# Will this change to a Trainium2 kernel pass its check?

The kernel runs 3 model parts in a row (bitnet, griffin, tinyllama) on the 8 cores of one Trainium2 chip. It is written with Tile and Bass and kept as a source tree under src/, which a build step joins into one file. The check builds it, runs it in the instruction-level simulator with the race detector on, and compares the outputs with a reference. The source before the change passes.

## The change

~~~diff
--- a/src/bitnet/attend.py
+++ b/src/bitnet/attend.py
@@ -69,7 +69,7 @@
         us[i].mix()
         if i % 3 == 2:
             g = i // 3
-            k.marks["mix"] = k.ex.gather(mix_landing(k, g), whole(k, "b_mix", g))
+            k.marks["mix"] = k.ex.gather(mix_landing(k, g), whole(k, "b_mix", g), tracked=g == 2)
     def score(i):
         us[i].score()
         if i % 3 == 2 and i < 8:
--- a/src/bitnet/out.py
+++ b/src/bitnet/out.py
@@ -15,7 +15,7 @@
         nc.vector.tensor_tensor(x2[j], ps[:], res[j], ALU.add)
         nc.vector.tensor_scalar(x2g[j], x2[j], k.cols.col("b_gm", j), None, ALU.mult)
         if j == 2:
-            k.marks[f"x2_{g}"] = k.ex.gather(x2_landing(k, g), whole(k, "b_x2g", g))
+            k.marks[f"x2_{g}"] = k.ex.gather(x2_landing(k, g), whole(k, "b_x2g", g), tracked=g == 1)
         nc.scalar.activation(sq[j], x2[j], ACT.Square)
         if j == 0:
             between()
--- a/src/bitnet/plan.py
+++ b/src/bitnet/plan.py
@@ -8,7 +8,7 @@
     Item("b_wkv", (P, 2, CHUNKS, KV_OWN), BF, LOAD, B_KV),
     Item("b_ga", (CHUNKS // RUN, RUN * P), BF, LOAD, B_IN),
     Item("b_ga32", (P, CHUNKS), F32, LOAD, B_IN),
-    Item("b_kvrow", (P, 3, 2, KV_OWN), BF, B_KV, B_Q),
+    Item("b_kvrow", (P, 3, 2, KV_OWN), BF, B_KV, B_ATTN),
     Item("b_kvall", (P, 3, 2, 640), BF, B_Q, B_Q),
     Item("b_kv", (P, 3, 2, 2, P), BF, B_Q, B_ATTN),
     Item("b_xown", (P, 2, 256), BF, LOAD, B_ATTN),
@@ -44,7 +44,7 @@
     Item("b_p", (P, T), BF, B_ATTN, B_ATTN, 6),
     Item("b_pT", (P, 3, P), BF, B_ATTN, B_ATTN, 3),
     Item("b_soft", (P, 4), F32, B_ATTN, B_ATTN, 6),
-    Item("b_mix", (P, OWN), BF, B_ATTN, B_OUT),
+    Item("b_mix", (P, OWN), BF, B_ATTN, B_UP),
     Item("b_mixh", (P, CHUNKS, HALF_T), BF, B_OUT, B_OUT),
     *(Item(f"b_hidh{g}", (P, FF_BLOCKS, CORES, n // 2), BF, B_DOWN, G_OUT if g == 2 else B_DOWN) for g, (_, n) in enumerate(TOKENS)),
     *(Item(f"b_hidth{g}", (FF_TAIL, CORES, n // 2), BF, B_DOWN, G_OUT if g == 2 else B_DOWN) for g, (_, n) in enumerate(TOKENS)),
--- a/src/common/exchange.py
+++ b/src/common/exchange.py
@@ -1,30 +1,46 @@
 from src.common.arena import Item
 from src.common.dims import BF, CORES, F32, GROUPS, P
 from src.common.stages import LAST, LOAD
-SENDS = 40
+SENDS, PERIODS = 40, 10
 BUFFERS = {"ex_a": (P, 9216, BF), "ex_b": (P, 9216, BF), "ex_t": (48, 2560, BF), "ex_p0": (CORES, 320, F32), "ex_p1": (CORES, 512, F32)}
 ITEMS = [Item(n, (p, c), t, LOAD, LAST) for n, (p, c, t) in BUFFERS.items()]
 class Exchange:
     def __init__(self, tc, stack, arena):
         self.tc, self.scope, self.ar = tc, stack, arena
         self.bufs = [arena.sb(n)[:] for n in BUFFERS]
+        self.sources, self.count, self.before = [], 0, None
     def claim(self, buf):
         self.bufs.append(buf)
     def open(self):
-        self.cc = self.scope.enter_context(self.tc.collective(replica_groups=GROUPS, shared_outs=self.bufs, sems=SENDS))
-        self.free = list(self.cc.sems)
+        self.cc = self.scope.enter_context(self.tc.collective(replica_groups=GROUPS, shared_outs=self.bufs, sems=SENDS + PERIODS))
+        self.free, self.slots = list(self.cc.sems[:SENDS]), list(self.cc.sems[SENDS:])
+        self.slot = self.slots.pop(0)
     def view(self, name, width, at=0, rows=None):
         buf = self.ar.sb(name)
         n = buf.shape[0] if rows is None else rows
         return buf[:n, at : at + CORES * width].rearrange("p (r f) -> p r f", r=CORES)
-    def _send(self, every, mine, **pattern):
-        sem = self.free.pop(0)
-        inc = self.cc.remote_dma_broadcast_einops(every, mine, remote_sem=sem, **pattern)
+    def _send(self, every, mine, tracked=False, **pattern):
+        sem, local = self.free.pop(0), None if tracked else self.slot
+        inc = self.cc.remote_dma_broadcast_einops(every, mine, remote_sem=sem, local_sem=local, **pattern)
         sent = self.cc.last_trigger
+        if not tracked:
+            self.count += self.tc.nc.gpsimd.remote_dma_broadcast_local_sem_inc
+            self.sources.append(mine)
         self.cc.wait_inc(sem, inc, acquire=[every])
         return sent
-    def gather(self, every, mine):
-        return self._send(every, mine, repeat="R p f -> S p R f")
+    def _settle(self, period):
+        slot, count, sources = period
+        self.cc.wait_inc(slot, count, acquire_for_writing=sources, block_collective=True)
+    def period(self):
+        if self.before:
+            self._settle(self.before)
+        self.before = (self.slot, self.count, self.sources)
+        self.slot, self.count, self.sources = self.slots.pop(0), 0, []
+    def close(self):
+        self._settle(self.before)
+        self._settle((self.slot, self.count, self.sources))
+    def gather(self, every, mine, tracked=False):
+        return self._send(every, mine, tracked, repeat="R p f -> S p R f")
     def scatter(self, every, mine):
         return self._send(every, mine, rearrange="R p S f -> S p R f")
     def stack(self, every, mine):
--- a/src/griffin/out.py
+++ b/src/griffin/out.py
@@ -14,7 +14,7 @@
         nc.vector.scalar_tensor_tensor(x2, ps[:], k.cols.col("g_b_o", j), y[j], ALU.add, ALU.add)
         nc.vector.tensor_scalar(mine[:, at], x2, k.cols.col("g_g_m", j), None, ALU.mult)
         if j == 1:
-            k.marks[f"x2b_{h}"] = k.ex.gather(enter.landing(k, h), mine)
+            k.marks[f"x2b_{h}"] = k.ex.gather(enter.landing(k, h), mine, tracked=h == 1)
         nc.scalar.activation(sq[j], x2, ACT.Square)
     blocks = [(ar.sb("g_wo"), j) for j in range(2)]
     sums(k, f"g_out{h}", blocks, landed(gates.landing(k, h)), leave)
--- a/src/griffin/plan.py
+++ b/src/griffin/plan.py
@@ -14,7 +14,7 @@
     Item("g_col", (P, 32), F32, B_UP, G_DOWN),
     Item("g_xg", (P, OWN), BF, B_UP, G_PROJ),
     Item("g_sq", (P, OWN), BF, B_UP, G_OUT),
-    Item("g_part", (1, 2 * T), F32, B_UP, G_UP),
+    Item("g_part", (1, 2 * T), F32, B_UP, G_DOWN),
     Item("g_rstd", (P, T), F32, G_PROJ, G_PROJ),
     Item("g_rstd0", (P, TH), F32, G_UP, G_UP),
     Item("g_rstd1", (P, TH), F32, G_UP, G_UP),
@@ -26,11 +26,11 @@
     Item("g_ub", (P, OWN), BF, G_PROJ, G_GATE),
     Item("g_gate", (P, 6, TH), F32, G_GATE, G_GATE, 4),
     Item("g_trail", (P, 2, T), F32, G_GATE, G_GATE),
-    Item("g_mix", (P, OWN), BF, G_GATE, G_OUT),
+    Item("g_mix", (P, OWN), BF, G_GATE, G_UP),
     Item("g_x2", (P, OWN), F32, G_OUT, G_DOWN),
-    Item("g_x2g", (P, OWN), BF, G_OUT, G_UP),
-    Item("g_part0", (P, CORES, OWN_H), BF, G_UP, G_DOWN),
-    Item("g_part1", (P, CORES, OWN_H), BF, G_UP, G_DOWN),
+    Item("g_x2g", (P, OWN), BF, G_OUT, G_DOWN),
+    Item("g_part0", (P, CORES, OWN_H), BF, G_UP, T_OUT),
+    Item("g_part1", (P, CORES, OWN_H), BF, G_UP, T_OUT),
     Item("g_hid0", (P, FF_BLOCKS * TH), BF, G_UP, G_DOWN),
     Item("g_hid1", (P, FF_BLOCKS * TH), BF, G_UP, G_DOWN),
     Item("g_y", (P, OWN), BF, G_DOWN, T_OUT),
--- a/src/schedule.py
+++ b/src/schedule.py
@@ -43,6 +43,7 @@
 def first_projections(k):
     for g in range(3):
         qkv.kv(k, g)
+    k.ex.period()
     k.read_index(k.nc.scalar)
     norm_in.turn_rope(k)
     norm_in.rope_tables(k)
@@ -57,6 +58,9 @@
         qkv.turn_keys(k, g)
     heads[2][2]()
 def bitnet(k):
+    def last_squares():
+        out.squares(k, 2)
+        k.ex.period()
     def first_norm():
         out.rstd_sum(k, 0)
         up.pack_tails(k, 1)
@@ -69,18 +73,20 @@
     norm_in.rstd(k)
     first_projections(k)
     attend.run(k, {1: lambda: None, 2: lambda: qkv.turn_keys(k, 2)})
+    k.ex.period()
     norm_in.residual(k)
     k.cols.turn("rows1", "b_s")
     k.nc.gpsimd.memset(k.ar.sb("b_wgut")[:], 0.0)
     out.run(k)
     k.stream.run("b_wgu1", "b_wgu2", after="mix")
-    k.stream.run("b_wd", "b_wdt", "b_wdx", "b_wdtx", after="x2_0")
+    k.stream.run("b_wd", "b_wdt", "b_wdx", "b_wdtx", after="x2_1")
     up.pack_tails(k, 0)
-    up.by_chunk(k, 0, {1: lambda: out.squares(k, 2), 7: first_norm, 13: first_spread})
+    up.by_chunk(k, 0, {1: last_squares, 7: first_norm, 13: first_spread})
     k.cols.turn("rows", "b_s")
     g_tables(k)
     k.stream.run("g_wu", "g_wy", "g_wr", "g_wi")
     up.group(k, 1)
+    k.ex.period()
     out.rstd_sum(k, 2)
     weave = Weave()
     weave.add(up.pieces(k, 2, early=True))
@@ -91,6 +97,7 @@
             out.rstd_spread(k, 2)
             weave.fill(2)
         enter.squares(k, h)
+    k.ex.period()
     k.nc.scalar.preload_act_table(ACT.Gelu_apprx_tanh)
     return weave
 def griffin(k, weave):
@@ -99,29 +106,33 @@
     proj.run(k, 1)
     k.nc.scalar.preload_act_table(ACT.Exp)
     weave.fill(1)
+    k.ex.period()
     k.stream.run("g_wo")
     for h in range(2):
         gates.run(k, h)
+    k.ex.period()
     t_tables(k)
-    k.stream.run("g_wd", after="g_1")
     weave.add(down.pieces(k, 2))
     for h in range(2):
         g_out.run(k, h)
         weave.fill(2)
-    k.stream.run("t_k", "t_wk1", "t_wv", "t_wq", "t_v", after="x2b_1")
+    k.stream.run("g_wd", "t_k", "t_wk1", "t_wv", "t_wq", "t_v", after="x2b_1")
     down.rows(k)
     for h in range(2):
         g_up.run(k, h)
+        if h == 0:
+            k.ex.period()
         if h == 1:
             down.send(k)
         g_down.project(k, h)
+    k.ex.period()
     t_load.double_keys(k)
     g_down.collect(k, 0, lambda k, j: None)
     g_down.rows(k, 0)
     cache.turn_keys(k, range(6))
     g_down.collect(k, 1, t_enter.ready)
     cache.turn_keys(k, range(6, 12))
-    k.stream.run("t_wo", after="y1")
+    k.stream.run("t_wo")
     k.sinks[0].store(k.outs[0])
     k.nc.scalar.preload_act_table(ACT.Exp)
 def tinyllama(k):
@@ -133,6 +144,7 @@
     t_attend.run(k)
     t_out.send_mix(k)
     t_out.project(k)
+    k.ex.close()
     t_out.finish(k)
 def run(k):
     with k.tc.manual_schedule():
--- a/src/tinyllama/plan.py
+++ b/src/tinyllama/plan.py
@@ -15,9 +15,9 @@
     Item("t_maskn", (P, 2, NB), BF, G_GATE, T_ATTN),
     Item("t_mask4", (P, 4), F32, G_GATE, T_ATTN),
     Item("t_mask16", (P, 16), F32, G_GATE, G_GATE),
-    Item("t_xg", (P, 2, B), BF, G_DOWN, T_QKV),
+    Item("t_xg", (P, 2, B), BF, G_DOWN, T_OUT),
     Item("t_sq", (P, 2 * B), BF, G_DOWN, T_QKV),
-    Item("t_part", (1, B), F32, G_DOWN, T_QKV),
+    Item("t_part", (1, B), F32, G_DOWN, T_OUT),
     Item("t_mine", (CORES, NB), F32, T_QKV, T_QKV),
     Item("t_x", (P, CHUNKS, NB), BF, T_QKV, T_QKV),
     Item("t_stat", (P, 8), F32, T_QKV, T_ATTN),
~~~

## Review

The diff rewrites the Exchange class so that most sends share a local semaphore per period and release their sources only when a later period or close() settles them. How do the rest of src/common/exchange.py's methods send?

~~~text
$ cat -n src/common/exchange.py | sed -n '1,70p'
1	from src.common.arena import Item
2	from src.common.dims import BF, CORES, F32, GROUPS, P
3	from src.common.stages import LAST, LOAD
4	SENDS = 40
5	BUFFERS = {"ex_a": (P, 9216, BF), "ex_b": (P, 9216, BF), "ex_t": (48, 2560, BF), "ex_p0": (CORES, 320, F32), "ex_p1": (CORES, 512, F32)}
6	ITEMS = [Item(n, (p, c), t, LOAD, LAST) for n, (p, c, t) in BUFFERS.items()]
7	class Exchange:
8	    def __init__(self, tc, stack, arena):
9	        self.tc, self.scope, self.ar = tc, stack, arena
10	        self.bufs = [arena.sb(n)[:] for n in BUFFERS]
11	    def claim(self, buf):
12	        self.bufs.append(buf)
13	    def open(self):
14	        self.cc = self.scope.enter_context(self.tc.collective(replica_groups=GROUPS, shared_outs=self.bufs, sems=SENDS))
15	        self.free = list(self.cc.sems)
16	    def view(self, name, width, at=0, rows=None):
17	        buf = self.ar.sb(name)
18	        n = buf.shape[0] if rows is None else rows
19	        return buf[:n, at : at + CORES * width].rearrange("p (r f) -> p r f", r=CORES)
20	    def _send(self, every, mine, **pattern):
21	        sem = self.free.pop(0)
22	        inc = self.cc.remote_dma_broadcast_einops(every, mine, remote_sem=sem, **pattern)
23	        sent = self.cc.last_trigger
24	        self.cc.wait_inc(sem, inc, acquire=[every])
25	        return sent
26	    def gather(self, every, mine):
27	        return self._send(every, mine, repeat="R p f -> S p R f")
28	    def scatter(self, every, mine):
29	        return self._send(every, mine, rearrange="R p S f -> S p R f")
30	    def stack(self, every, mine):
31	        return self._send(every, mine, repeat="R p f -> S (R p) f")
~~~

The file shows that gather, scatter and stack all go through _send, with one semaphore per send; it does not show the source tiles. Which sends exist, by the callers of these methods, and which streams wait on a mark?

~~~text
$ grep -rnE '\.(gather|scatter|stack)\(|marks|stream\.run|\.claim\(|ex\.open|last_trigger' src
src/griffin/gates.py:39:        k.marks[f"g_{h}"] = k.ex.gather(landing(k, h), mine)
src/griffin/down.py:16:    k.marks[f"y1_{h}"] = k.ex.scatter(landing(k, h), mine[:])
src/griffin/proj.py:46:    k.marks[f"u_{h}"] = k.ex.gather(u_landing(k, h), mine)
src/griffin/enter.py:12:    k.marks[f"y0_{h}"] = k.ex.gather(landing(k, h), mine)
src/griffin/enter.py:18:    k.ex.stack(ar.sb("ex_p1")[:, tokens(h)], part)
src/griffin/out.py:17:            k.marks[f"x2b_{h}"] = k.ex.gather(enter.landing(k, h), mine)
src/griffin/out.py:23:    k.ex.stack(ar.sb("ex_p0")[:, tokens(h)], part)
src/schedule.py:23:    stream.run(*(f"b_x{b}_{i}" for i in range(2) for b in range(3)), "b_wkv")
src/schedule.py:29:    stream.run("b_wqx", "b_wq", "b_rope", "b_wo", "b_wox", "b_wgu0", "b_xown", "b_xownb", "b_xext")
src/schedule.py:76:    k.stream.run("b_wgu1", "b_wgu2", after="mix")
src/schedule.py:77:    k.stream.run("b_wd", "b_wdt", "b_wdx", "b_wdtx", after="x2_0")
src/schedule.py:82:    k.stream.run("g_wu", "g_wy", "g_wr", "g_wi")
src/schedule.py:87:    k.stream.run("g_wm", "g_wg")
src/schedule.py:102:    k.stream.run("g_wo")
src/schedule.py:106:    k.stream.run("g_wd", after="g_1")
src/schedule.py:111:    k.stream.run("t_k", "t_wk1", "t_wv", "t_wq", "t_v", after="x2b_1")
src/schedule.py:124:    k.stream.run("t_wo", after="y1")
src/common/rank0.py:15:        k.ex.claim(self.rows[:, :])
src/common/rank0.py:33:                wait_for(k.tc, copy, k.marks[after], "the exchange goes first")
src/common/kit.py:22:        self.marks = {}
src/common/kit.py:24:        self.ex.open()
src/common/stream.py:31:            wait_for(tc, section, self.k.marks[after], "the exchange goes first")
src/common/exchange.py:23:        sent = self.cc.last_trigger
src/tinyllama/enter.py:12:        k.marks["y1"] = k.ex.gather(k.ex.view("ex_b", 2 * B), ar.sb("t_xg")[:].rearrange("p j b -> p (j b)"))
src/tinyllama/enter.py:15:        k.ex.stack(ar.sb("ex_p1")[:, :B], ar.sb("t_part")[:])
src/tinyllama/out.py:7:    k.ex.gather(k.ex.view("ex_b", 4 * NB, MIX_AT), k.ar.sb("t_mixT")[:].rearrange("p m b -> p (m b)"))
src/tinyllama/out.py:18:    k.ex.gather(k.ex.view("ex_b", 2 * B, OUT_AT), y[:].rearrange("p j b -> p (j b)"))
src/bitnet/up.py:56:    k.marks[f"hid_{g}"] = k.ex.gather(hid_landing(k, g), k.ar.sb(f"b_hid{g}")[:])
src/bitnet/up.py:61:    k.ex.gather(tail_landing(k, g), out[:])
src/bitnet/attend.py:72:            k.marks["mix"] = k.ex.gather(mix_landing(k, g), whole(k, "b_mix", g))
src/bitnet/qkv.py:11:    k.marks["kv"] = k.ex.gather(kv_landing(k, g), own.rearrange("p s n -> p (s n)"))
src/bitnet/out.py:18:            k.marks[f"x2_{g}"] = k.ex.gather(x2_landing(k, g), whole(k, "b_x2g", g))
src/bitnet/out.py:32:    k.ex.stack(ar.sb("ex_p0")[:, span(g)], out)
~~~

The grep lists seventeen gather, scatter or stack call lines and stream.run lines that name mix, x2_0, g_1, x2b_1 and y1; all five also stand in the diff's hunks. In what order do the calls and streams of bitnet run in src/schedule.py, where the diff inserts period()?

~~~text
$ cat -n src/schedule.py | sed -n '14,93p'
14	from src.tinyllama import out as t_out
15	from src.tinyllama import qkv as t_qkv
16	def start(k):
17	    nc, stream = k.nc, k.stream
18	    load.gains_in(k)
19	    nc.scalar.preload_act_table(ACT.Exp)
20	    k.read_index(nc.vector)
21	    consts.make(nc, k.ar)
22	    load.clear(k)
23	    stream.run(*(f"b_x{b}_{i}" for i in range(2) for b in range(3)), "b_wkv")
24	    k.read_index(nc.sync, nc.gpsimd)
25	    consts.warm(nc, k.ar, "warm7", 9)
26	    norm_in.gains(k)
27	    consts.warm(nc, k.ar, "warm7", 9)
28	    stream.fine = True
29	    stream.run("b_wqx", "b_wq", "b_rope", "b_wo", "b_wox", "b_wgu0", "b_xown", "b_xownb", "b_xext")
30	    load.gains(k)
31	    g_load.columns(k)
32	    t_load.columns(k)
33	    k.cols.load("rows", "rows")
34	    attend.masks(k)
35	def g_tables(k):
36	    rates.columns(k)
37	    proj.zero_pad(k)
38	    proj.tap_matrices(k)
39	def t_tables(k):
40	    tables.rotation(k)
41	    tables.masks(k)
42	    tables.zero_queries(k)
43	def first_projections(k):
44	    for g in range(3):
45	        qkv.kv(k, g)
46	    k.read_index(k.nc.scalar)
47	    norm_in.turn_rope(k)
48	    norm_in.rope_tables(k)
49	    heads = [qkv.queries(k, j) for j in (2, 0, 1)]
50	    for i, (sums, products, _) in enumerate(heads):
51	        sums()
52	        products()
53	        if i:
54	            heads[i - 1][2]()
55	        qkv.pick(k, i)
56	    for g in range(2):
57	        qkv.turn_keys(k, g)
58	    heads[2][2]()
59	def bitnet(k):
60	    def first_norm():
61	        out.rstd_sum(k, 0)
62	        up.pack_tails(k, 1)
63	    def first_spread():
64	        out.rstd_spread(k, 0)
65	        up.pack_tails(k, 2)
66	    start(k)
67	    norm_in.stats(k)
68	    norm_in.turn_x(k)
69	    norm_in.rstd(k)
70	    first_projections(k)
71	    attend.run(k, {1: lambda: None, 2: lambda: qkv.turn_keys(k, 2)})
72	    norm_in.residual(k)
73	    k.cols.turn("rows1", "b_s")
74	    k.nc.gpsimd.memset(k.ar.sb("b_wgut")[:], 0.0)
75	    out.run(k)
76	    k.stream.run("b_wgu1", "b_wgu2", after="mix")
77	    k.stream.run("b_wd", "b_wdt", "b_wdx", "b_wdtx", after="x2_0")
78	    up.pack_tails(k, 0)
79	    up.by_chunk(k, 0, {1: lambda: out.squares(k, 2), 7: first_norm, 13: first_spread})
80	    k.cols.turn("rows", "b_s")
81	    g_tables(k)
82	    k.stream.run("g_wu", "g_wy", "g_wr", "g_wi")
83	    up.group(k, 1)
84	    out.rstd_sum(k, 2)
85	    weave = Weave()
86	    weave.add(up.pieces(k, 2, early=True))
87	    k.stream.run("g_wm", "g_wg")
88	    for h in range(2):
89	        down.group(k, h, lambda: enter.ready(k, h))
90	        if h == 0:
91	            out.rstd_spread(k, 2)
92	            weave.fill(2)
93	        enter.squares(k, h)
~~~

The same grep points to src/common/stream.py line 31, where a mark named by after is waited for. What does a streamed weight wait for besides that mark, and on which queue does it go?

~~~text
$ cat -n src/common/stream.py | sed -n '1,60p'
1	from src.common.dims import row_bytes
2	from src.common.order import wait_for
3	RING = {"big": 10, "small": 1, "rows": 2}
4	LIMIT, MANY = 256 * 1024, 4
5	def cut(out, in_):
6	    if len(out.shape) < 3:
7	        return [(out, in_)]
8	    n, step = out.shape[1], out.shape[0] * row_bytes((1, *out.shape[2:]), out.dtype)
9	    if step > LIMIT and len(out.shape) == 3:
10	        width = out.shape[2] * LIMIT // step
11	        spans = [slice(a, min(a + width, out.shape[2])) for a in range(0, out.shape[2], width)]
12	        return [(out[:, i : i + 1, at], in_[:, i : i + 1, at]) for i in range(n) for at in spans]
13	    many = max(1, min(LIMIT // step, MANY))
14	    return [(out[:, a : min(a + many, n)], in_[:, a : min(a + many, n)]) for a in range(0, n, many)]
15	class Stream:
16	    def __init__(self, k, loads):
17	        self.k, self.loads, self.fine = k, loads, False
18	        self.sems = {q: [k.tc.alloc_semaphore(f"{q}{i}", fresh=True) for i in range(n)] for q, n in RING.items()}
19	        self.turn = dict.fromkeys(RING, 0)
20	    def run(self, *items, after=None, queue="big"):
21	        for item in items:
22	            self._load(item, after, queue)
23	            after = None
24	    def _load(self, item, after, queue):
25	        tc, tile = self.k.tc, self.k.ar.sb(item)
26	        pieces = self.loads[item](self.k, tile)
27	        if self.fine:
28	            pieces = [piece for pair in pieces for piece in cut(*pair)]
29	        section = self.issue(tile, pieces, queue)
30	        if after is not None:
31	            wait_for(tc, section, self.k.marks[after], "the exchange goes first")
32	    def issue(self, tile, pieces, queue):
33	        tc = self.k.tc
34	        engine = tc.nc.scalar if queue == "small" else tc.nc.sync
35	        sem = self.sems[queue][self.turn[queue] % RING[queue]]
36	        self.turn[queue] += 1
37	        with tc.tile_critical(done={(sem, 16 * len(pieces)): [tile[:]]}) as section:
38	            for out, in_ in pieces:
39	                engine.dma_start(out=out, in_=in_).then_inc(sem, 16)
40	        return section
~~~

Lines 20-40 of stream.py show one done-section per item, on nc.sync for the default queue, with the mark as an added wait for the first item, and schedule.py lines 14-93 show the order of calls in bitnet around the period() calls inserted there. Candidate hazards: a source tile's bytes handed on before its period settles, a sync load stuck behind a late settle, a shared local semaphore met by another period, a mark whose send changed meaning. How does src/common/arena.py, named through Item in the plan hunks, place tiles?

~~~text
$ cat -n src/common/arena.py | sed -n '1,70p'
1	from dataclasses import dataclass
2	from src.common.dims import row_bytes
3	SBUF_BYTES = 206 * 1024
4	BANK_BYTES = 2048
5	BANKS = 8
6	ALIGN = 64
7	@dataclass(frozen=True)
8	class Item:
9	    name: str
10	    shape: tuple
11	    dtype: object
12	    first: int
13	    last: int
14	    copies: int = 1
15	    def one(self):
16	        return -(-row_bytes(self.shape, self.dtype) // ALIGN) * ALIGN
17	    def bytes(self):
18	        return self.one() * self.copies
19	def pack(items):
20	    placed, offsets = [], {}
21	    for it in sorted(items, key=lambda i: (-i.bytes(), i.first, i.name)):
22	        live = sorted((o, o + n) for o, n, a, b in placed if a <= it.last and it.first <= b)
23	        at = 0
24	        for lo, hi in live:
25	            if lo - at >= it.bytes():
26	                break
27	            at = max(at, hi)
28	        assert at + it.bytes() <= SBUF_BYTES, f"arena: no room for {it.name} at {at}, {it.bytes()} bytes"
29	        assert it.name not in offsets, f"arena: {it.name} is listed twice"
30	        offsets[it.name] = at
31	        placed.append((at, it.bytes(), it.first, it.last))
32	    return offsets
33	class Arena:
34	    def __init__(self, tc, stack, items, banks):
35	        self.items = {it.name: it for it in items}
36	        self.offsets = pack(items)
37	        self.pool = stack.enter_context(tc.sbuf_pool(name="arena", bufs=1))
38	        self.banks = stack.enter_context(tc.psum_pool(name="banks", bufs=1))
39	        self.plan = banks
40	        self.tiles, self.turn, self.made = {}, {}, 0
41	    def _tile(self, it, copy):
42	        self.made += 1
43	        tag = f"{it.name}_{self.made}"
44	        return self.pool.tile(list(it.shape), it.dtype, name=tag, tag=tag, offset=self.offsets[it.name] + copy * it.one())
45	    def sb(self, name):
46	        if name not in self.tiles:
47	            self.tiles[name] = self._tile(self.items[name], 0)
48	        return self.tiles[name]
49	    def next(self, name):
50	        it = self.items[name]
51	        n = self.turn.get(name, 0)
52	        self.turn[name] = n + 1
53	        return self._tile(it, n % it.copies)
54	    def bank(self, name, i, shape, dtype):
55	        k = self.plan[name][i % len(self.plan[name])]
56	        assert k * BANK_BYTES + row_bytes(shape, dtype) <= BANKS * BANK_BYTES, shape
57	        self.made += 1
58	        tag = f"bank{k}_{self.made}"
59	        return self.banks.tile(list(shape), dtype, name=tag, tag=tag, offset=k * BANK_BYTES)
~~~

The diff edits the plan in src/bitnet/plan.py for b_kvrow and b_mix. Which stage ranges do the sources b_x2g, b_hid, b_hidt, the square parts and the streamed bitnet weights have, and could a source's range end before the period that holds its send settles?

~~~text
$ cat -n src/bitnet/plan.py | sed -n '1,75p'
1	from src.bitnet.config import CHUNKS, D, FF_BLOCKS, FF_OWN, FF_TAIL, HALF_T, KV_OWN, OWN, PIECES, RUN, T, TOKENS
2	from src.common.arena import Item
3	from src.common.dims import BF, CORES, F32, P
4	from src.common.stages import B_ATTN, B_DOWN, B_IN, B_KV, B_OUT, B_Q, B_UP, G_OUT, G_PROJ, LOAD, T_OUT
5	ITEMS = [
6	    *(Item(f"b_x{b}_{i}", (m, s.stop - s.start), BF, LOAD, B_IN) for b, (_, m) in enumerate(TOKENS) for i, s in enumerate(PIECES)),
7	    Item("b_junk", (P, 3, D), BF, B_IN, B_IN),
8	    Item("b_wkv", (P, 2, CHUNKS, KV_OWN), BF, LOAD, B_KV),
9	    Item("b_ga", (CHUNKS // RUN, RUN * P), BF, LOAD, B_IN),
10	    Item("b_ga32", (P, CHUNKS), F32, LOAD, B_IN),
11	    Item("b_kvrow", (P, 3, 2, KV_OWN), BF, B_KV, B_Q),
12	    Item("b_kvall", (P, 3, 2, 640), BF, B_Q, B_Q),
13	    Item("b_kv", (P, 3, 2, 2, P), BF, B_Q, B_ATTN),
14	    Item("b_xown", (P, 2, 256), BF, LOAD, B_ATTN),
15	    Item("b_xownb", (64, 256), BF, LOAD, B_ATTN),
16	    Item("b_xext", (64, 3, P), BF, LOAD, B_ATTN),
17	    Item("b_xT", (P, CHUNKS, T), BF, B_IN, B_ATTN),
18	    Item("b_xres", (P, OWN), F32, B_IN, B_OUT),
19	    Item("b_stat", (P, 16), F32, LOAD, B_DOWN),
20	    Item("b_rope", (P, 2, 3, 64), BF, LOAD, B_Q),
21	    Item("b_rstd", (P, T), F32, B_IN, B_Q),
22	    Item("b_cosq", (P, T), F32, B_IN, B_ATTN),
23	    Item("b_sinq", (P, T), F32, B_IN, B_ATTN),
24	    Item("b_turn", (P, T), BF, B_Q, B_ATTN, 6),
25	    Item("b_wq", (P, CHUNKS, 256), BF, LOAD, B_Q),
26	    Item("b_wqx", (P, CHUNKS, P), BF, LOAD, B_ATTN),
27	    Item("b_wo", (P, CHUNKS, 256), BF, LOAD, B_OUT),
28	    Item("b_wox", (P, CHUNKS, P), BF, LOAD, B_OUT),
29	    Item("b_wgu0", (P, 8, 2 * FF_OWN), BF, LOAD, G_PROJ),
30	    Item("b_wgu1", (P, 8, 2 * FF_OWN), BF, LOAD, G_PROJ),
31	    Item("b_wgu2", (P, 4, 2 * FF_OWN), BF, LOAD, G_PROJ),
32	    Item("b_wgut", (P, CHUNKS, P), BF, B_ATTN, G_PROJ),
33	    Item("b_wd", (P, CORES, FF_BLOCKS, 256), BF, B_Q, G_OUT),
34	    Item("b_wdx", (P, CORES, FF_BLOCKS, P), BF, B_OUT, G_OUT),
35	    Item("b_wdt", (FF_TAIL, CORES, 256), BF, B_Q, G_OUT),
36	    Item("b_wdtx", (FF_TAIL, CORES, P), BF, B_OUT, G_OUT),
37	    Item("b_krot", (P, 3, 2, P), BF, B_Q, B_Q),
38	    Item("b_ktmp", (P, 3, 4, 2, 64), BF, B_Q, B_Q),
39	    Item("b_kT", (P, 2, T), BF, B_Q, B_ATTN),
40	    Item("b_qT", (P, 2, T), BF, B_Q, B_ATTN),
41	    Item("b_qx", (P, HALF_T), BF, B_Q, B_ATTN),
42	    Item("b_masks", (64, 2, 192), BF, LOAD, B_IN),
43	    Item("b_maskx", (64, 192), BF, LOAD, B_ATTN),
44	    Item("b_p", (P, T), BF, B_ATTN, B_ATTN, 6),
45	    Item("b_pT", (P, 3, P), BF, B_ATTN, B_ATTN, 3),
46	    Item("b_soft", (P, 4), F32, B_ATTN, B_ATTN, 6),
47	    Item("b_mix", (P, OWN), BF, B_ATTN, B_OUT),
48	    Item("b_mixh", (P, CHUNKS, HALF_T), BF, B_OUT, B_OUT),
49	    *(Item(f"b_hidh{g}", (P, FF_BLOCKS, CORES, n // 2), BF, B_DOWN, G_OUT if g == 2 else B_DOWN) for g, (_, n) in enumerate(TOKENS)),
50	    *(Item(f"b_hidth{g}", (FF_TAIL, CORES, n // 2), BF, B_DOWN, G_OUT if g == 2 else B_DOWN) for g, (_, n) in enumerate(TOKENS)),
51	    Item("b_x2", (P, OWN), F32, B_OUT, G_OUT),
52	    Item("b_x2g", (P, OWN), BF, B_OUT, B_UP),
53	    Item("b_sq", (P, OWN), BF, B_OUT, B_UP),
54	    Item("b_part", (1, T), F32, B_OUT, B_UP),
55	    *(Item(f"b_rstd2_{g}", (P, n), F32, B_UP, G_PROJ if g == 2 else B_UP) for g, (_, n) in enumerate(TOKENS)),
56	    Item("b_act", (P, 3, P), F32, B_UP, G_PROJ, 3),
57	    *(Item(f"b_hid{g}", (P, FF_BLOCKS * n), BF, B_UP, G_OUT if g == 2 else B_DOWN) for g, (_, n) in enumerate(TOKENS)),
58	    *(Item(f"b_hidt{g}", (FF_TAIL, n), BF, B_UP, G_OUT if g == 2 else B_DOWN) for g, (_, n) in enumerate(TOKENS)),
59	    Item("b_y", (P, OWN), BF, B_UP, G_OUT),
60	    Item("b_yrow", (P, 3, 256), BF, B_DOWN, T_OUT),
61	    Item("b_yrowx", (64, 3, P), BF, B_DOWN, T_OUT),
62	]
63	BANKS = {
64	    "b_x": (0, 1, 2, 3), "b_stat": (4,), "b_tables": (5, 6), "b_kv": (7, 0, 1), "b_q": (2, 3, 7),
65	    "b_s": (0, 1), "b_turn": (2, 3), "b_mix": (4,),
66	    "b_out": (6, 7, 5), "b_up": (0, 1, 2, 3, 6, 7), "b_tail": (5,), "b_down": (6, 7, 4),
67	    "b_up2": (0, 1, 6, 7, 2, 3), "b_down2": (0, 7, 4), "b_rows": (4, 5),
68	}
~~~

The earlier grep pointed to src/common/rank0.py line 33, which waits for a mark, and line 15, which claims a buffer. Where does it take its mark from, and are its sends handled outside _send?

~~~text
$ cat -n src/common/rank0.py | sed -n '1,50p'
1	from concourse import mybir
2	from concourse.libnrt import PhysicalAddress, fabric_of
3	from src.common.dims import BF, CORES
4	from src.common.order import wait_for
5	NODE = 128
6	FABRIC = fabric_of("TRN2")
7	def _places():
8	    return {pa.to_logical(): pa for pa in map(PhysicalAddress.from_phys, range(NODE))}
9	def _mask(a, b):
10	    return FABRIC.reachable_engines(a.rid, a.se_id, b.rid, b.se_id)
11	class RowSink:
12	    def __init__(self, k, name, shape):
13	        self.k, self.places, self.sent = k, _places(), 0
14	        self.rows = k.nc.dram_tensor(name, list(shape), BF)
15	        k.ex.claim(self.rows[:, :])
16	    def send(self, pieces):
17	        self.sem = self.k.ex.free.pop(0)
18	        tc, cc = self.k.tc, self.k.ex.cc
19	        for arm in tc.SwitchCoreId([mybir.EngineType.Pool], n=NODE):
20	            rank = arm.logical % CORES
21	            to = self.places[arm.logical - rank]
22	            todo = pieces(rank, self.rows)
23	            for out, in_ in todo:
24	                cc.remote_dma(out, in_, remote_sem=self.sem, pid=to.pnc, routing_id=to.rid, dma_engine_mask=_mask(arm.pa, to))
25	        self.sent = len(todo)
26	    def store(self, out, after=None):
27	        k, to = self.k, self.places[0]
28	        total = self.sent * sum(_mask(self.places[r], to).bit_count() for r in range(CORES))
29	        with k.tc.If(k.core(k.nc.sync).id < 1):
30	            k.ex.cc.wait_inc(self.sem, total, acquire=[self.rows[:, :]])
31	            copy = k.nc.sync.dma_start(out=out[:, :], in_=self.rows[:, :])
32	            if after is not None:
33	                wait_for(k.tc, copy, k.marks[after], "the exchange goes first")
~~~

arena.py lines 19-32 give offsets by stage ranges, with bytes shared only between items whose ranges do not meet; rank0.py line 33 takes a mark from a caller not yet seen. In bitnet/plan.py b_x2g and b_part end at B_UP. Which first stages do the griffin weights and sources have that are streamed before a settle?

~~~text
$ cat -n src/griffin/plan.py | sed -n '1,60p'
1	from src.common.arena import Item
2	from src.common.dims import BF, CORES, F32, P
3	from src.common.stages import B_DOWN, B_UP, G_DOWN, G_GATE, G_OUT, G_PROJ, G_UP, T_OUT
4	from src.griffin.config import CHUNKS, D, FF_BLOCKS, FF_OWN, OWN, OWN_H, T, TAPS, TH
5	ITEMS = [
6	    Item("g_wu", (P, CHUNKS, 256), BF, B_UP, G_PROJ),
7	    Item("g_wy", (P, CHUNKS, 256), BF, B_UP, G_PROJ),
8	    Item("g_wr", (P, CHUNKS, 256), BF, B_UP, G_GATE),
9	    Item("g_wi", (P, CHUNKS, 256), BF, B_UP, G_GATE),
10	    Item("g_wo", (P, CHUNKS, 256), BF, G_GATE, G_OUT),
11	    Item("g_wg", (P, CHUNKS, FF_OWN), BF, B_DOWN, G_UP),
12	    Item("g_wm", (P, CHUNKS, FF_OWN), BF, B_DOWN, G_UP),
13	    Item("g_wd", (P, FF_BLOCKS, D), BF, G_OUT, G_DOWN),
14	    Item("g_col", (P, 32), F32, B_UP, G_DOWN),
15	    Item("g_xg", (P, OWN), BF, B_UP, G_PROJ),
16	    Item("g_sq", (P, OWN), BF, B_UP, G_OUT),
17	    Item("g_part", (1, 2 * T), F32, B_UP, G_UP),
18	    Item("g_rstd", (P, T), F32, G_PROJ, G_PROJ),
19	    Item("g_rstd0", (P, TH), F32, G_UP, G_UP),
20	    Item("g_rstd1", (P, TH), F32, G_UP, G_UP),
21	    Item("g_diag", (P, TAPS, 2, P), BF, B_UP, G_PROJ),
22	    Item("g_pad", (P, 2, T + TAPS - 1), BF, B_UP, G_PROJ),
23	    Item("g_tmp", (P, TH), F32, G_PROJ, G_UP, 8),
24	    Item("g_side", (P, 2, T), F32, G_PROJ, G_GATE),
25	    Item("g_u", (P, 2, T), F32, G_PROJ, G_GATE),
26	    Item("g_ub", (P, OWN), BF, G_PROJ, G_GATE),
27	    Item("g_gate", (P, 6, TH), F32, G_GATE, G_GATE, 4),
28	    Item("g_trail", (P, 2, T), F32, G_GATE, G_GATE),
29	    Item("g_mix", (P, OWN), BF, G_GATE, G_OUT),
30	    Item("g_x2", (P, OWN), F32, G_OUT, G_DOWN),
31	    Item("g_x2g", (P, OWN), BF, G_OUT, G_UP),
32	    Item("g_part0", (P, CORES, OWN_H), BF, G_UP, G_DOWN),
33	    Item("g_part1", (P, CORES, OWN_H), BF, G_UP, G_DOWN),
34	    Item("g_hid0", (P, FF_BLOCKS * TH), BF, G_UP, G_DOWN),
35	    Item("g_hid1", (P, FF_BLOCKS * TH), BF, G_UP, G_DOWN),
36	    Item("g_y", (P, OWN), BF, G_DOWN, T_OUT),
37	    Item("g_yrow", (P, 2, 256), BF, G_DOWN, T_OUT),
38	]
39	BANKS = {
40	    "g_stat": (5,), "g_conv": (5, 1), "g_proj0": (0, 1, 2, 3), "g_proj1": (4, 6, 7, 0),
41	    "g_gates0": (0, 1, 6, 7), "g_gates1": (2, 3, 4, 0), "g_out0": (1, 6), "g_out1": (2, 3),
42	    "g_up0": (0, 1, 2, 3), "g_up1": (4, 6, 7, 0), "g_down0": (1, 2), "g_down1": (3, 5), "g_sum": (0, 4, 6, 7), "g_rows": (4,),
43	}
~~~

The plan import line and the tinyllama hunk name stages: in what order do they stand, and do t_k, t_wk1, t_wv, t_wq or t_v begin in a stage after g_mix's new last stage G_UP or g_x2g's G_DOWN?

~~~text
$ grep -rnE '^ *\*?\(?Item\("t_|^ *"?[A-Z_, ]+ = .*range|LAST|^[A-Z_]+ *= *[0-9]|\.store\(|stage' src
src/main.py:10:from src.common.stages import LAST
src/main.py:33:        arena = Arena(tc, stack, consts.items(LAST) + EXCHANGE + BITNET + GRIFFIN + TINYLLAMA, {**WARM, **b_banks, **g_banks, **t_banks})
src/griffin/config.py:4:OWN = 2 * T
src/griffin/config.py:5:OWN_H = 2 * TH
src/griffin/config.py:6:EPS = 1e-6
src/griffin/config.py:7:TAPS = 4
src/griffin/config.py:8:RATE = 8.0
src/griffin/config.py:9:FF_OWN = 512
src/griffin/plan.py:3:from src.common.stages import B_DOWN, B_UP, G_DOWN, G_GATE, G_OUT, G_PROJ, G_UP, T_OUT
src/schedule.py:125:    k.sinks[0].store(k.outs[0])
src/schedule.py:132:    k.sinks[1].store(k.outs[1])
src/common/stages.py:1:LOAD, B_IN, B_KV, B_Q, B_ATTN, B_OUT, B_UP, B_DOWN, G_PROJ, G_GATE, G_OUT, G_UP, G_DOWN, T_QKV, T_ATTN, T_OUT = range(16)
src/common/stages.py:2:LAST = T_OUT
src/common/rank0.py:5:NODE = 128
src/common/arena.py:3:SBUF_BYTES = 206 * 1024
src/common/arena.py:4:BANK_BYTES = 2048
src/common/arena.py:5:BANKS = 8
src/common/arena.py:6:ALIGN = 64
src/common/dims.py:2:CORES = 8
src/common/dims.py:3:GROUPS = [list(range(CORES))]
src/common/dims.py:4:P = 128
src/common/consts.py:3:from src.common.stages import B_ATTN, B_UP, LOAD
src/common/exchange.py:3:from src.common.stages import LAST, LOAD
src/common/exchange.py:4:SENDS = 40
src/common/exchange.py:6:ITEMS = [Item(n, (p, c), t, LOAD, LAST) for n, (p, c, t) in BUFFERS.items()]
src/tinyllama/config.py:9:SCALE = 0.125
src/tinyllama/config.py:10:EPS = 1e-6
src/tinyllama/config.py:11:FIRST = 256 - B
src/tinyllama/plan.py:3:from src.common.stages import G_DOWN, G_GATE, G_UP, T_ATTN, T_OUT, T_QKV
src/tinyllama/plan.py:6:    Item("t_k", (P, NB, SC * E), BF, G_UP, G_DOWN),
src/tinyllama/plan.py:7:    Item("t_kT", (P, PAIRS, S), BF, G_DOWN, T_ATTN),
src/tinyllama/plan.py:8:    Item("t_v", (P, NB, SC * E), BF, G_UP, T_ATTN),
src/tinyllama/plan.py:9:    Item("t_wq", (P, CHUNKS, G * E), BF, G_UP, T_QKV),
src/tinyllama/plan.py:10:    Item("t_wk", (P, CHUNKS, 2 * E), BF, G_UP, T_QKV),
src/tinyllama/plan.py:11:    Item("t_wk1", (P, CHUNKS, E), BF, G_UP, T_QKV),
src/tinyllama/plan.py:12:    Item("t_wv", (P, CHUNKS, E), BF, G_UP, T_QKV),
src/tinyllama/plan.py:13:    Item("t_rot", (P, 2, E), BF, G_GATE, T_QKV),
src/tinyllama/plan.py:14:    Item("t_rot32", (P, 3, 2, E), F32, G_GATE, G_GATE),
src/tinyllama/plan.py:15:    Item("t_maskn", (P, 2, NB), BF, G_GATE, T_ATTN),
src/tinyllama/plan.py:16:    Item("t_mask4", (P, 4), F32, G_GATE, T_ATTN),
(72 lines in all)
~~~

stages.py orders the stages; t_k, t_v and t_wq begin at G_UP, g_wm and g_wg at B_DOWN; the t_mixT row was cut off. Open hazards: b_hidh0 over b_x2g or b_part before their settle, a final source sent after close(), local_sem handling, room. Where are b_hidh and the last sends written, and what ranges have t_mixT and t_wo?

~~~text
$ grep -rnE 'b_hidh|b_hidth|def (finish|project|send_mix|send|rows|halves|group|rows|pieces|by_chunk)\(|Item\("t_(m|y|w|q|o)|OUT_AT|b_part|g_part|"b_kvrow|"t_y' src
src/griffin/down.py:7:def project(k, h):
src/griffin/down.py:9:    hid, mine = ar.sb(f"g_hid{h}"), ar.sb(f"g_part{h}")
src/griffin/down.py:27:def rows(k, h):
src/griffin/down.py:33:def send(k):
src/griffin/down.py:34:    def pieces(rank, rows):
src/griffin/plan.py:17:    Item("g_part", (1, 2 * T), F32, B_UP, G_UP),
src/griffin/plan.py:32:    Item("g_part0", (P, CORES, OWN_H), BF, G_UP, G_DOWN),
src/griffin/plan.py:33:    Item("g_part1", (P, CORES, OWN_H), BF, G_UP, G_DOWN),
src/griffin/enter.py:16:    part, sq = ar.sb("g_part")[:, tokens(h)], ar.sb("g_sq")[:, slot(h)]
src/griffin/out.py:21:    part = ar.sb("g_part")[:, tokens(h)]
src/common/rank0.py:16:    def send(self, pieces):
src/tinyllama/plan.py:9:    Item("t_wq", (P, CHUNKS, G * E), BF, G_UP, T_QKV),
src/tinyllama/plan.py:10:    Item("t_wk", (P, CHUNKS, 2 * E), BF, G_UP, T_QKV),
src/tinyllama/plan.py:11:    Item("t_wk1", (P, CHUNKS, E), BF, G_UP, T_QKV),
src/tinyllama/plan.py:12:    Item("t_wv", (P, CHUNKS, E), BF, G_UP, T_QKV),
src/tinyllama/plan.py:15:    Item("t_maskn", (P, 2, NB), BF, G_GATE, T_ATTN),
src/tinyllama/plan.py:16:    Item("t_mask4", (P, 4), F32, G_GATE, T_ATTN),
src/tinyllama/plan.py:17:    Item("t_mask16", (P, 16), F32, G_GATE, G_GATE),
src/tinyllama/plan.py:21:    Item("t_mine", (CORES, NB), F32, T_QKV, T_QKV),
src/tinyllama/plan.py:25:    Item("t_qb", (P, 4, NB), BF, T_QKV, T_QKV),
src/tinyllama/plan.py:27:    Item("t_qs", (P, QUADS, 2, 32), BF, G_GATE, T_ATTN),
src/tinyllama/plan.py:33:    Item("t_mix", (P, 2, E), BF, T_ATTN, T_ATTN),
src/tinyllama/plan.py:36:    Item("t_wo", (P, CHUNKS, 256), BF, G_DOWN, T_OUT),
src/tinyllama/plan.py:37:    Item("t_yT", (P, 2, B), BF, T_OUT, T_OUT),
src/tinyllama/plan.py:38:    Item("t_y", (B, 2, D // 2), BF, T_OUT, T_OUT),
src/tinyllama/plan.py:39:    Item("t_mixT", (P, 4, NB), BF, T_ATTN, T_OUT),
src/tinyllama/load.py:6:    def pieces(k, t):
src/tinyllama/out.py:5:MIX_AT, OUT_AT = 5120, 6144
src/tinyllama/out.py:6:def send_mix(k):
src/tinyllama/out.py:8:def project(k):
src/tinyllama/out.py:12:    y = ar.sb("t_yT")
src/tinyllama/out.py:18:    k.ex.gather(k.ex.view("ex_b", 2 * B, OUT_AT), y[:].rearrange("p j b -> p (j b)"))
src/tinyllama/out.py:19:def finish(k):
src/tinyllama/out.py:21:    got = k.ex.view("ex_b", 2 * B, OUT_AT)
src/tinyllama/out.py:28:        y, at = ar.sb("t_y")[:, h, :], slice(h * D // 2, (h + 1) * D // 2)
src/bitnet/down.py:5:def pieces(k, g, ready=lambda: None):
src/bitnet/down.py:11:        h, ht = ar.sb(f"b_hidh{g}"), ar.sb(f"b_hidth{g}")
src/bitnet/down.py:29:def group(k, g, ready=lambda: None):
src/bitnet/down.py:32:def rows(k):
src/bitnet/down.py:46:def send(k):
(55 lines in all)
~~~

Where in the library are local_sem, acquire_for_writing and block_collective, the arguments in the _send and _settle hunks, treated?

~~~text
$ grep -rnE 'local_sem( |=|:|,| is)|acquire_for_writing|block_collective|broadcast_local_sem_inc' lib/concourse
(library or docs, not printed)
~~~

The greps show the last send at tinyllama/out.py line 18, inside project and so before close(), t_mixT and t_yT last to T_OUT, and b_hidh in bitnet down.pieces; open_sends.py line 2 says that Tile waits there for no semaphores but its own completion ones, and line 654 belongs to a message that GpSimd has not waited for a local_sem count on every path. Which period holds each g_part stack, whose tile the diff ends at G_DOWN?

~~~text
$ grep -rnE 'squares\(|^def (run|group|sums|rstd\w*|project|collect)\(|(out|enter|g_out|x_out)\.\w+\(k|^from src.griffin|ex\.stack|weave\.fill|def fill|send\(k|_hid\(' src/griffin
src/griffin/gates.py:2:from src.griffin.config import OWN_H, TH, slot, tokens
src/griffin/gates.py:3:from src.griffin.proj import landed, sums, u_landing
src/griffin/gates.py:6:def run(k, h):
src/griffin/down.py:3:from src.griffin.config import FF_BLOCKS, OWN_H, T, TH, slot, tokens
src/griffin/down.py:4:from src.griffin.up import hidden
src/griffin/down.py:7:def project(k, h):
src/griffin/down.py:17:def collect(k, h, ready):
src/griffin/down.py:33:def send(k):
src/griffin/proj.py:3:from src.griffin.config import CHUNKS, OWN_H, TAPS, TH, slot, tokens
src/griffin/proj.py:4:from src.griffin.enter import landing, rstd_spread, rstd_sum
src/griffin/proj.py:11:def sums(k, banks, blocks, acts, leave, first=0):
src/griffin/proj.py:16:def run(k, h):
src/griffin/rates.py:2:from src.griffin.config import RATE
src/griffin/plan.py:4:from src.griffin.config import CHUNKS, D, FF_BLOCKS, FF_OWN, OWN, OWN_H, T, TAPS, TH
src/griffin/enter.py:4:from src.griffin.config import D, EPS, OWN_H, TH, slot, tokens
src/griffin/enter.py:14:def squares(k, h):
src/griffin/enter.py:18:    k.ex.stack(ar.sb("ex_p1")[:, tokens(h)], part)
src/griffin/enter.py:19:def rstd_sum(k, h):
src/griffin/enter.py:22:def rstd_spread(k, h):
src/griffin/up.py:2:from src.griffin import enter
src/griffin/up.py:3:from src.griffin.config import FF_BLOCKS, TH
src/griffin/up.py:4:from src.griffin.out import rstd_spread, rstd_sum
src/griffin/up.py:5:from src.griffin.proj import landed, sums
src/griffin/up.py:8:def run(k, h):
src/griffin/up.py:10:    acts = landed(enter.landing(k, h))
src/griffin/load.py:2:from src.griffin.config import TAPS
src/griffin/out.py:4:from src.griffin import enter, gates
src/griffin/out.py:5:from src.griffin.config import D, EPS, TH, slot, tokens
src/griffin/out.py:6:from src.griffin.proj import landed, sums
src/griffin/out.py:7:def run(k, h):
src/griffin/out.py:17:            k.marks[f"x2b_{h}"] = k.ex.gather(enter.landing(k, h), mine)
src/griffin/out.py:23:    k.ex.stack(ar.sb("ex_p0")[:, tokens(h)], part)
src/griffin/out.py:24:def rstd_sum(k, h):
src/griffin/out.py:27:def rstd_spread(k, h):
~~~

The last grep showed both g_part stacks below def run in griffin/out.py and enter.squares, with no other top-level def of the pattern between run and line 23, so the out stacks fall before the h == 0 period. What remains open is the library's check of open sends and the room in the arena. Does the changed kernel pass?

## Verdict

1. For sends that are not tracked, the change replaces Tile's own completion semaphore by one local semaphore per period; such a source is settled by the second period() after its send, or by close(). 2. Count: the hunks add nine period() calls, so ten slots are used of PERIODS = 10; each slot is fresh and has one wait for its summed count, after its sends. 3. Overwritten sources: arena.py line 22 shares bytes only outside stage ranges. b_kvrow settles after attend (B_ATTN); b_mix in by_chunk (B_UP); b_x2g and b_part after up.group(1), before g_wm and g_wg (B_DOWN) are streamed; b_hid0 and b_hid1 at the end of bitnet; g_xg before gates and g_wo; g_ub after gates, before g_wd; g_mix in g_up; g_x2g and g_part after g_down.project, within G_DOWN; g_part0 and g_part1 at close(), with T_OUT. 4. griffin/out.py line 23 sends its stack inside run, so before the period at h == 0. 5. tinyllama/out.py line 18 sends inside project, before close(); t_mixT and t_yT last to T_OUT. 6. Marks: mix, x2_1 and x2b_1 are tracked; y1 and g_1 lose their stream waits; the order of nc.sync loads and ring turns is unchanged. RowSink sends keep their own completion. 7. Open: the place of the hid_2 send (likely by G_PROJ), the arena's room under longer ranges, and open_sends.py's rule at the Pool switch in rank0.py. These weigh less than the closed risk of overwriting, so a pass is likely.

Forecast: passes.

## The check

~~~text
tile_stack_bitnet_griffin_tinyllama.py: 45 modules, 1769 lines
Relative error of output 0 in the simulator: 5.371e-03
Relative error of output 1 in the simulator: 6.940e-03
Relative error of output 2 in the simulator: 7.062e-03
1 passed
~~~

## What the pass rests on

The check passed, which left the rule for open sends unexplained; the earlier grep pointed to lib/concourse/open_sends.py lines 654 and 656.

~~~text
$ cat -n lib/concourse/open_sends.py | sed -n '590,669p'
(library or docs, not printed)
~~~

Does the build check, by the head of the same file, cover other engines' writes to the sources?

~~~text
$ cat -n lib/concourse/open_sends.py | sed -n '1,70p'
(library or docs, not printed)
~~~

The head of the file speaks of ring resets under sends counted on a local_sem, not of other engines' writes to the sources. The _settle hunk passes acquire_for_writing for that. What does lib/concourse/tile.py say and do with acquire_for_writing?

~~~text
$ grep -rnE 'acquire_for_writing|block_collective' lib/concourse/tile.py
(library or docs, not printed)
~~~

The grep pointed to lib/concourse/tile.py lines 733 to 806, where the wait's buffers are held against writers. Which instructions does the executed wait hold back when no source is named, and is an empty list accepted?

~~~text
$ cat -n lib/concourse/tile.py | sed -n '728,807p'
(library or docs, not printed)
~~~

tile.py lines 742-753 showed that this core's later writes of the buffers named in acquire_for_writing wait, that a settle executed with block_collective=True holds back, on the Pool queue, whatever this collective sends, signals or waits for after it, and that such a wait need not name a buffer. Do writers on other engines need those names, once the Pool wait and all counts stay in place?

In _settle the list acquire_for_writing=sources is what makes a later write to a sent tile's bytes wait until the period's local semaphore shows that the sends have read them. The Pool wait for the full count stays. Without the names, vector, scalar or nc.sync writes to bytes that the arena hands on in the next stage may start while a send still reads them, unless another chain of waits orders the two.

~~~diff
--- a/src/common/exchange.py
+++ b/src/common/exchange.py
@@ -30,7 +30,7 @@
         return sent
     def _settle(self, period):
         slot, count, sources = period
-        self.cc.wait_inc(slot, count, acquire_for_writing=sources, block_collective=True)
+        self.cc.wait_inc(slot, count, block_collective=True)
     def period(self):
         if self.before:
             self._settle(self.before)
~~~

The kernel should build, and the simulator run should fail with a data race (RaceCondition) between a broadcast's read of its source tile and a later write to the same SBUF bytes on the same core.

~~~text
tile_stack_bitnet_griffin_tinyllama.py: 45 modules, 1769 lines
E   concourse.bass_interp.WorkerRaceCondition: Worker process crashed during simulation: 1 (exit code 1), 2 (exit code 1), 3 (exit code 1), 4 (exit code 1), 5 (exit code 1), 6 (exit code 1), 7 (exit code 1), 8 (exit code 1)
E   Worker 1 raised bass_rust.RaceCondition: Single-core race (core 0)
E   WRITE(g_wg_213_1715) without proper synchronization with prior op READ(b_x2g_149_896) that updates collective_42_88 to 16, but this WRITE only waited on collective_42_88 >= 0. The prior op reads the source of core 0's remote-DMA group 7: 8 of 8 directions arrived; core 0 semaphore 123: arrival value 2, this WRITE is ordered after 16; core 6 semaphore 123: arrival value 4, this WRITE is ordered after 0; core 5 semaphore 123: arrival value 4, this WRITE is ordered after 0; core 1 semaphore 123: arrival value 6, this WRITE is ordered after 0; core 4 semaphore 123: arrival value 6, this WRITE is ordered after 0; core 3 semaphore 123: arrival value 6, this WRITE is ordered after 0; core 7 semaphore 123: arrival value 6, this WRITE is ordered after 0; core 2 semaphore 123: arrival value 6, this WRITE is ordered after 0 (semaphore values counted in increments since the start of the program). The current op is SDMA packets on HWDGE queue of SP (qSPDynamicHW) engines 0,1,2,3,4,5,6,7,8,9,10,11,12,13,14,15 (#117 on engine 0).
E   Prior Instruction I-973 :  PL RemoteDMABroadcastHostgenTriggerAnt wait:S[DVE_88]>=92 out=[dt.bfloat16@ex_b_2_101_set:[[9216, 128], [1, 2560]]] in=[dt.bfloat16@b_x2g_149_896_set:[[800, 128], [1, 320]]] contiguous_bytes=640 remote_sem=123 remote_sem_name=collective_6_88 local_sem_update=SyncUpdate(sync_type='semaphore', id=159, ant_name='collective_42_88', update_mode='sem-add-imm', update_value=16, update_reg=None) src_stride_d=0 src_stride_i=262144 src_stride_j=0 dst_stride_s=640 dst_stride_i=262144 dst_stride_j=0 dim_i=128 dim_j=1 dst_shared=False cce=0 cce_dtype=0 replica_group_size=8 port_peer_only=False  layer=timed_kernel
E   Current Instruction I-1721 :  SP DMACopy out=[dt.bfloat16@g_wg_213_1715_set+3072:[[8192, 128], [512, 2], [1, 512]]] in=[dt.bfloat16@griffin_w_mgate_set+393216:[[512, 128], [65536, 2], [1, 512]]] queue=qSPDynamicHW mode=Copy oob_is_err=True cce_op=AluOpType.bypass single_packet=False ant_dge_precooked=True  update:S[big7]+=16 layer=timed_kernel
E   Prior READ AP: PhysicalAccessPattern(ap=[[800, 128], [1, 320]], offset=0, dtype=dt.bfloat16, dynamic_ap_info=None, memref='b_x2g_149_896', memsetref='b_x2g_149_896_set', shape_register=None, bass_ap=None)
E   Current WRITE AP: PhysicalAccessPattern(ap=[[8192, 128], [512, 2], [1, 512]], offset=3072, dtype=dt.bfloat16, dynamic_ap_info=None, memref='g_wg_213_1715', memsetref='g_wg_213_1715_set', shape_register=None, bass_ap=None)
E   Shadow view of prior READ:848
E   Shadow view of current WRITE:1318
E   Prior Instruction Traceback:
E     File "test_sim_stack_bitnet_griffin_tinyllama.py", line 1161, in test_tile_stack_bitnet_griffin_tinyllama
E       _rtest()
E     File "test_sim_stack_bitnet_griffin_tinyllama.py", line 867, in test_tile_stack_bitnet_griffin_tinyllama
E       _ret = tile_stack_bitnet_griffin_tinyllama_kernel(tc, ins, outs)
E     File "src/main.py:34, in tile_stack_bitnet_griffin_tinyllama_kernel
E       schedule__run(common_kit__Kit(tc, stack, ins, outs, arena, {**bitnet_load__LOADS, **griffin_load__LOADS, **tinyllama_load__LOADS}))
E     File "src/schedule.py:151, in schedule__run
E       schedule__griffin(k, schedule__bitnet(k))
E     File "src/schedule.py:80, in schedule__bitnet
E       bitnet_out__run(k)
E     File "src/bitnet/out.py:34, in bitnet_out__run
E       bitnet_out__group(k, 0)
E     File "src/bitnet/out.py:18, in bitnet_out__group
E       k.marks[f"x2_{g}"] = k.ex.gather(bitnet_blocks__x2_landing(k, g), bitnet_blocks__whole(k, "b_x2g", g), tracked=g == 1)
E     File "src/common/exchange.py:43, in gather
E       return self._send(every, mine, tracked, repeat="R p f -> S p R f")
E     File "src/common/exchange.py:24, in _send
E       inc = self.cc.remote_dma_broadcast_einops(every, mine, remote_sem=sem, local_sem=local, **pattern)
E     File "concourse/tile.py", line 989, in remote_dma_broadcast_einops
E     File "concourse/bass.py", line 830, in remote_dma_broadcast_einops
E   Current Instruction Traceback:
E     File "test_sim_stack_bitnet_griffin_tinyllama.py", line 1161, in test_tile_stack_bitnet_griffin_tinyllama
E       _rtest()
E     File "test_sim_stack_bitnet_griffin_tinyllama.py", line 867, in test_tile_stack_bitnet_griffin_tinyllama
E       _ret = tile_stack_bitnet_griffin_tinyllama_kernel(tc, ins, outs)
E     File "src/main.py:34, in tile_stack_bitnet_griffin_tinyllama_kernel
E       schedule__run(common_kit__Kit(tc, stack, ins, outs, arena, {**bitnet_load__LOADS, **griffin_load__LOADS, **tinyllama_load__LOADS}))
E     File "src/schedule.py:151, in schedule__run
...
E     File "src/common/stream.py:39, in issue
E       engine.dma_start(out=out, in_=in_).then_inc(sem, 16)
E   caused by RuntimeError: in instruction I-1721: OpDebugInfo(OpDebugInfoData { op_name: None, tensorizer_id: None, filename: Some("tile_stack_bitnet_griffin_tinyllama.py"), lineno: Some(476), bass_funcname: Some("common_stream__Stream.issue"), kernel_name: Some("test_tile_stack_bitnet_griffin_tinyllama:timed_kernel"), 
E   (The other workers' errors are in this exception's `raised`, and on stderr.)
1 failed
~~~

## Why

In src/common/exchange.py, `_settle` names the period's sources in `acquire_for_writing`; by the `wait_inc` docstring in lib/concourse/tile.py, this core's later writes to buffers its `local_sem` sends read, once named there, wait for the count. One such source is b_x2g, whose stage range ends at B_UP; g_wg begins at B_DOWN and is streamed on nc.sync. With the names removed and the Pool wait kept, the run raised RaceCondition: the g_wg write waited on collective_42_88 >= 0, although the b_x2g send's read updates it to 16. That run removed the names for every period at once, and its printed report shows this one pair; it isolates neither the other sources nor the lengthened stage ranges. In these runs, the kernel passed with its sent sources held against later writes, and raced where g_wg's load was not ordered behind the send's read.

Read before the verdict: src/common/exchange.py:1-70, src/schedule.py:14-93, src/common/stream.py:1-60, src/common/arena.py:1-70, src/bitnet/plan.py:1-75, src/common/rank0.py:1-50, src/griffin/plan.py:1-60.
